# Will this change to a Trainium2 kernel pass its check?

The kernel runs 3 model parts in a row (internlm, longf, tinymoe) on the 8 cores of one Trainium2 chip. It is written with Tile and Bass and kept as a source tree under src/, which a build step joins into one file. The check builds it, runs it in the instruction-level simulator with the race detector on, and compares the outputs with a reference. The source before the change passes.

## The change

~~~diff
--- a/src/common/memory.py
+++ b/src/common/memory.py
@@ -7,5 +7,6 @@
 WORK = BIASES + 1792
 WORK_END = END
 EARLY = C
+LATE = C + 12_288
 GATHERED = D + 8192
 
--- a/src/longf/config.py
+++ b/src/longf/config.py
@@ -17,6 +17,6 @@
 SOURCE_CORES = 3
 NEAR = 96
 NEAR_TILES = 3
-BANK_COLUMNS = 512
+NEAR_PARTS = (512, 256)
 ROW_QKV, ROW_O, ROW_DOWN, ROWS = 0, 1, 2, 3
 
--- a/src/longf/loads.py
+++ b/src/longf/loads.py
@@ -1,7 +1,7 @@
 import concourse.bass as bass
 from src.common.stream import Load
 from src.common.types import P
-from src.longf.config import HALF, HEAD, HEADS, NEAR, OWN, ROW_DOWN, ROW_O, ROW_QKV, STEPS, WIDTH, WORKERS
+from src.longf.config import HALF, HEAD, HEADS, HIDDEN_STEPS, NEAR, OWN, ROW_DOWN, ROW_O, ROW_QKV, STEPS, WIDTH, WORKERS
 HEAD_COLUMNS = HEADS * HEAD
 def by_step(src):
     return src.rearrange("(s p) n -> p s n", p=P)
@@ -19,6 +19,8 @@
         tile = getattr(plan, name)
         yield Load(tile, tile[:], by_step(k.ins[f"longf_{name}"][:, :]))
 def norm_loads(k, plan):
+    for name, columns in (("b_up", slice(0, HIDDEN_STEPS)), ("b_down", slice(HIDDEN_STEPS, None))):
+        yield Load(plan.biases, plan.biases[:, columns], k.ins[f"longf_{name}"][:].rearrange("(s p) -> p s", p=P))
     for name, tile in plan.near_norm.items():
         yield Load(tile, tile[:], k.ins[f"longf_{name}"][:].unsqueeze(0).to_broadcast([NEAR, WIDTH]))
     for name, tile in plan.norm.items():
@@ -29,5 +31,4 @@
     for h in range(2):
         src = plan.x_rows[bass.ds(core * OWN, OWN), h * HALF : (h + 1) * HALF]
         yield Load(plan.x_own, plan.x_own[h * OWN : (h + 1) * OWN, :], src)
-    yield Load(plan.b_down, plan.b_down[:], k.ins["longf_b_down"][:].rearrange("(s p) -> s p", p=P))
 
--- a/src/longf/near.py
+++ b/src/longf/near.py
@@ -2,10 +2,11 @@
 from src.common.evac import copy
 from src.common.norms import add_parts, layer_norm
 from src.common.pe import chain, cut, flip
-from src.common.types import ALU, BF16, F32, FN, P
-from src.longf.config import BANK_COLUMNS, EPS, HIDDEN_STEPS, NEAR, ROW_DOWN, ROW_O, ROWS, STEPS, WIDTH, WINDOW, WORKERS
+from src.common.types import ALU, BF16, CORES, F32, FN, P
+from src.longf.config import EPS, HIDDEN_STEPS, NEAR, NEAR_PARTS, ROW_DOWN, ROW_O, ROWS, STEPS, WIDTH, WINDOW, WORKERS
 from src.longf.tokens import rows_of
-COLUMNS = (slice(0, BANK_COLUMNS), slice(BANK_COLUMNS, WIDTH))
+COLUMNS = (slice(0, NEAR_PARTS[0]), slice(NEAR_PARTS[0], WIDTH))
+BANKS = [NEAR, 2 * NEAR_PARTS[0]]
 def constants(k, plan):
     nc = k.nc
     for n, pick in enumerate(plan.picks):
@@ -14,11 +15,12 @@
     nc.gpsimd.memset(plan.near_mask[:], 0.0)
     keep(nc, plan.near_mask[:], 1, ALU.is_ge, WINDOW - 1, -2, MASKED)
     keep(nc, plan.near_mask[:], -1, ALU.is_ge, WINDOW + 1, 2, MASKED)
-def wide_chain(k, out, pairs, start, stop):
-    for columns in COLUMNS:
+    nc.gpsimd.tensor_scalar_mul(plan.eighth[:], plan.biases[:, HIDDEN_STEPS:], 1.0 / CORES)
+def wide_chain(k, out, pairs, start, stop, banks=COLUMNS):
+    for columns in banks:
         chain(k.nc, out[:, columns], [(lhsT, rhs[:, columns]) for lhsT, rhs in pairs], start=start, stop=stop)
 def begin_projection(k, plan, before):
-    out = plan.near_out = k.near.take("near_out", [NEAR, 2 * BANK_COLUMNS], F32)
+    out = plan.near_out = k.near.take("near_out", BANKS, F32)
     bias = (k.consts.row(ROW_O, ROWS, NEAR), plan.rows[:])
     wide_chain(k, out, [bias, *((pick[:], rows_of(before, n)) for n, pick in enumerate(plan.picks))], True, False)
 def norm(k, plan, out, z, which):
@@ -40,16 +42,17 @@
         chain(k.nc, bank[:, f, :], pairs, start=False, stop=f == HIDDEN_STEPS - 1)
     k.nc.scalar.activation(plan.near_hidden[:], bank[:], FN.Gelu_apprx_tanh)
 def begin_lower(k, plan):
-    out = plan.near_down = k.near.take("near_down", [NEAR, 2 * BANK_COLUMNS], F32)
+    out = plan.near_down = k.near.take("near_down", BANKS, F32)
     bias = (k.consts.row(ROW_DOWN, ROWS, NEAR, k.consts.eighth), plan.rows[:])
     wide_chain(k, out, [bias, (k.consts.eighth[:NEAR, :NEAR], plan.near_mid[:])], True, False)
 def lower(k, link, plan):
-    wide_chain(k, plan.near_down, [(plan.near_hidden[:, f, :], plan.w_down[:, f, :]) for f in range(HIDDEN_STEPS)], False, True)
-    half = WIDTH // 2
-    copy(k.nc, "dve", plan.near_part[:, :half], plan.near_down[:, :half])
-    copy(k.nc, "act", plan.near_part[:, half:], plan.near_down[:, half:WIDTH])
-    link.gather(plan.near_parts[:], plan.near_part[:], "R t c -> S t R c")
+    pairs = [(plan.near_hidden[:, f, :], plan.w_down[:, f, :]) for f in range(HIDDEN_STEPS)]
+    for columns, part, parts, engine in zip(COLUMNS, plan.near_part, plan.near_parts, ("act", "dve")):
+        wide_chain(k, plan.near_down, pairs, False, True, [columns])
+        copy(k.nc, engine, part[:], plan.near_down[:, columns])
+        link.gather(parts[:], part[:], "R t c -> S t R c")
 def finish(k, plan):
-    add_parts(k.nc, plan.near_sum[:], plan.near_parts[:])
+    for columns, parts in zip(COLUMNS, plan.near_parts):
+        add_parts(k.nc, plan.near_sum[:, columns], parts[:])
     norm(k, plan, plan.near_y[:], plan.near_sum[:], "m")
 
--- a/src/longf/own.py
+++ b/src/longf/own.py
@@ -23,16 +23,16 @@
     link.gather(plan.midT_all[:], plan.midT[:], "R p s t -> S p R s t")
 def lift(k, plan, f):
     bank = k.scores.take("hidden2", [P, TOKENS], F32)
-    bias = (plan.b_up[:], k.consts.ident[0:HIDDEN_STEPS, f : f + 1].to_broadcast([HIDDEN_STEPS, TOKENS]))
-    steps = [(plan.w_up[:, s, f * P : (f + 1) * P], plan.midT_all[:, :, s, :]) for s in range(STEPS)]
-    chain(k.nc, bank[:], [bias, *steps])
-    k.nc.scalar.activation(plan.hidden[:, f, :], bank[:], FN.Gelu_apprx_tanh)
+    chain(k.nc, bank[:], [(plan.w_up[:, s, f * P : (f + 1) * P], plan.midT_all[:, :, s, :]) for s in range(STEPS)])
+    k.nc.scalar.activation(plan.hidden[:, f, :], bank[:], FN.Gelu_apprx_tanh, bias=plan.biases[:, f : f + 1])
 def lower(k, plan, s):
     bank = k.scores.take("down2", [P, TOKENS], F32)
-    bias = (plan.b_down[:], k.consts.eighth[0:STEPS, s : s + 1].to_broadcast([STEPS, TOKENS]))
-    steps = [(plan.w_down[:, f, s * P : (s + 1) * P], plan.hidden[:, f, :]) for f in range(HIDDEN_STEPS)]
-    chain(k.nc, bank[:], [bias, *steps])
-    copy(k.nc, "act" if s % 2 else "dve", plan.part[:, :, s, :], bank[:].rearrange("p (r t) -> p r t", t=OWN))
+    chain(k.nc, bank[:], [(plan.w_down[:, f, s * P : (s + 1) * P], plan.hidden[:, f, :]) for f in range(HIDDEN_STEPS)])
+    sums, bias = bank[:].rearrange("p (r t) -> p r t", t=OWN), plan.eighth[:, s : s + 1]
+    if s % 2:
+        k.nc.scalar.activation(plan.part[:, :, s, :], sums, FN.Identity, bias=bias)
+    else:
+        k.nc.vector.tensor_scalar_add(plan.part[:, :, s, :], sums, bias)
 def scatter_parts(link, plan):
     link.scatter(plan.parts[:], plan.part[:].rearrange("p r s t -> p r (s t)"), "R p S c -> S p R c")
 def finish(k, link, plan):
--- a/src/longf/plan.py
+++ b/src/longf/plan.py
@@ -1,7 +1,7 @@
 from src.common.arena import D, Ring
-from src.common.memory import BIASES, EARLY, GATHERED, WEIGHTS2, WORK, WORK_END, X_OWN, Y_ALL
+from src.common.memory import BIASES, EARLY, GATHERED, LATE, WEIGHTS2, WORK, WORK_END, X_OWN, Y_ALL
 from src.common.types import BF16, CORES, F32, P
-from src.longf.config import HALF, HEADS, HIDDEN_STEPS, NEAR, NEAR_TILES, OWN, QKV, ROWS, STEPS, TILES, TOKENS, WIDTH
+from src.longf.config import HALF, HEADS, HIDDEN_STEPS, NEAR, NEAR_PARTS, NEAR_TILES, OWN, QKV, ROWS, STEPS, TILES, TOKENS, WIDTH
 class Plan:
     def __init__(self, k):
         a = k.arena
@@ -28,27 +28,29 @@
         self.near_mix = s.take("near_mix", [P, NEAR], BF16, "attn2-crit2")
         self.near_mix_all = s.take("near_mix_all", [P, CORES, NEAR], BF16, "attn2-crit2")
         self.mix_all = s.take("mix2_all", [P, CORES, OWN], BF16, "attn2-ffn2")
-        self.picks = [s.take("pick", [P, NEAR], BF16, "attn2-crit2") for _ in range(2)]
-        self.b_down = s.take("b_down", [STEPS, P], BF16, "attn2-ffn2")
         self.near_hidden = s.take("near_hidden", [P, HIDDEN_STEPS, NEAR], BF16, "crit2")
         self.weighted, self.flipped = {}, {}
     def _near(self, k):
-        s = k.area(EARLY, EARLY + 12_288)
+        s = k.area(EARLY, LATE)
         names = ("g_a", "b_a", "g_m", "b_m")
         self.near_norm = {n: s.take(f"near_{n}", [NEAR, WIDTH], BF16, "proj1-crit2") for n in names}
         self.norm = {n: s.take(n, [P, HALF], BF16, "proj1-ffn2") for n in names}
         self.x_own = s.take("x2_own", [P, HALF], BF16, "attn2-ffn2")
-        self.sum = s.take("sum2", [P, HALF], F32, "ffn2")
-        self.near_mask = s.take("near_mask", [NEAR, NEAR_TILES * P], BF16, "attn2-crit2")
-        s = k.area(Y_ALL, Y_ALL + 12_288)
+        self.near_mask = s.take("near_mask", [NEAR, NEAR_TILES * P], BF16, "proj1-crit2")
+        self.picks = [s.take("pick", [P, NEAR], BF16, "proj1-crit2") for _ in range(2)]
+        self.biases = s.take("biases", [P, HIDDEN_STEPS + STEPS], BF16, "proj1-ffn2")
+        self.eighth = s.take("b_down_eighth", [P, STEPS], F32, "proj1-ffn2")
+        s = k.area(LATE, LATE + 24_576)
         self.near_wide = s.take("near_wide", [NEAR, WIDTH], BF16, "crit2")
         self.near_mid = s.take("near_mid", [NEAR, WIDTH], BF16, "crit2")
         self.near_midT = s.take("near_midT", [P, STEPS, NEAR], BF16, "crit2")
-        self.near_part = s.take("near_part", [NEAR, WIDTH], BF16, "crit2")
+        self.near_part = [s.take("near_part", [NEAR, width], BF16, "crit2") for width in NEAR_PARTS]
         self.near_sum = s.take("near_sum", [NEAR, WIDTH], F32, "crit2")
+        s = k.area(Y_ALL, Y_ALL + 4096)
         self.near_y = s.take("near_y", [NEAR, WIDTH], BF16, "crit2-out")
         self.scratch = s.ring("scratch2", [P, 24], F32, 2, "crit2-ffn2")
-        self.near_parts = k.arena.sbuf("near_parts", [NEAR, CORES, WIDTH], BF16, GATHERED, "attn2-crit2")
+        s = k.area(GATHERED, GATHERED + 12_288)
+        self.near_parts = [s.take("near_parts", [NEAR, CORES, width], BF16, "attn2-crit2") for width in NEAR_PARTS]
     def _own(self, k):
         s = k.area(Y_ALL + 12_288, BIASES)
         self.part = s.take("part2", [P, CORES, STEPS, OWN], BF16, "ffn2")
@@ -58,6 +60,8 @@
         self.hidden = s.take("hidden2", [P, HIDDEN_STEPS, TOKENS], BF16, "ffn2")
         self.wide = s.take("wide2", [P, HALF], BF16, "ffn2")
         self.y = s.take("y2", [P, HALF], BF16, "ffn2")
+        s = k.area(X_OWN, Y_ALL)
+        self.sum = s.take("sum2", [P, HALF], F32, "ffn2")
         self.total = s.take("total2", [P, STEPS, OWN], BF16, "ffn2")
         s = k.area(GATHERED + 12_288, GATHERED + 28_672)
         self.midT_all = s.take("mid2T_all", [P, CORES, STEPS, OWN], BF16, "attn2-ffn2")
--- a/src/schedule.py
+++ b/src/schedule.py
@@ -46,9 +46,6 @@
     def internlm(self):
         k, p = self.k, self.one
         pool_core = k.nc.gpsimd.partition_id()
-        def project_out(i):
-            output1.project_out(k, self.link, p, i)
-            output1.store_output(k, p, i)
         return {
             "R": lambda i: tokens1.statistics(k, p, i, pool_core),
             "F": lambda i: tokens1.flip_tokens(k, p, i),
@@ -58,7 +55,8 @@
             "S": lambda i: attention1.weigh(k, p, i),
             "T": lambda i: attention1.flip_weights(k, p, i),
             "V": lambda i: attention1.mix_values(k, self.link, p, i),
-            "O": project_out,
+            "O": lambda i: output1.project_out(k, self.link, p, i),
+            "U": lambda i: output1.store_output(k, p, i),
         }
     def longf(self):
         k, p = self.k, self.two
@@ -66,7 +64,8 @@
             tokens2.keep_rows(k, p, self.one, j)
             tokens2.flip_tokens(k, p, self.one, j)
         def open_links():
-            self.connect([t[:] for t in (p.near_mix_all, p.near_parts, p.mix_all, p.midT_all, p.parts)] + [p.y_rows[:, :]], 6)
+            arrivals = (p.near_mix_all, *p.near_parts, p.mix_all, p.midT_all, p.parts)
+            self.connect([t[:] for t in arrivals] + [p.y_rows[:, :]], 7)
         group = attention2.near_group()
         tile = attention2.tile_group
         near_steps = (
@@ -111,9 +110,11 @@
     def tinymoe(self):
         k, p = self.k, self.three
         rows = self.two.near_y[:]
-        hidden = {}
+        sums, hidden = {}, {}
         def lift(x):
-            hidden[x] = experts3.lift(k, p, x)
+            sums[x] = experts3.lift(k, p, x)
+        def gate(x):
+            hidden[x] = experts3.gate(k, p, x, sums[x])
         def lower(x):
             if x == 0:
                 self.sums = experts3.output_banks(k)
@@ -133,6 +134,7 @@
             "Y": lambda x: self.k.stream.load(loads3.lower_loads(k, p, x)),
             "m": lambda n: token_steps[n](),
             "L": lift,
+            "A": gate,
             "D": lower,
             "Z": last,
         }
--- a/src/score.py
+++ b/src/score.py
@@ -1,22 +1,23 @@
 INTERNLM = """
-E0
+E0 C
 R0 F0 G0 R1 G1 J00 J01 F1 J02 J03
 J10 J11 K0 J12 S0 J13 F2 T0 R2
-J20 V0 J21 K1 J22 S1 J23 F3 T1 R3
-J30 V1 J31 K2 J32 S2 J33 F4 T2 R4 Y0 B
+J20 V0 J21 K1 J22 S1 J23 F3 T1 R3 B
+J30 V1 J31 K2 J32 S2 J33 F4 T2 R4 Y0 N E1 Y1
 J40 V2 J41 K3 J42 S3 J43 O1 T3
-V3 K4 S4 O2 O0 T4 V4
+V3 K4 S4 O2 O3 T4 V4
 """
 CROSSING = """
-C N X0 P0 O3 H0 X1 P1 H1 w0 O4 t0 v0 Q
+O0 X0 P0 H0 X1 P1 H1 w0 M
 """
 LONGF = """
-X2 P2 H2 a0 n0 w1 a1 a2 E1 Y1 E2
-t1 v1 X3 P3 H3 w2 w3 t2 v2 t3 v3 W o0
-n1 n2 n3 n4 n5 o1
-n6 o2
+X2 P2 H2 a0 n0 O4 Q a1 a2 t0 v0
+w1 t1 v1 X3 P3 H3 w2 w3
+n1 t2 v2 t3 v3 W o0
+n2 n3 n4 n5 o1
+n6 o2 U1 U2 U3 U4 U0 E2
 """
 TINYMOE = """
-M m0 m1 m2 L0 u0 u1 u2 D0 E3 Y3 d0 d1 d2 d3 d4 d5 o3 L1 D1 o4 Y2 E4 Y4 L2 D2 L3 D3 L4 D4 Z
+m0 m1 L0 m2 A0 L1 D0 A1 E3 Y3 u0 u1 u2 d0 d1 d2 d3 d4 d5 o3 L2 D1 A2 o4 Y2 E4 Y4 D2 L3 A3 L4 D3 A4 D4 Z
 """
 
--- a/src/tinymoe/experts.py
+++ b/src/tinymoe/experts.py
@@ -2,13 +2,15 @@
 from src.common.types import ALU, F32, FN, P
 from src.tinymoe.config import BANK_COLUMNS, EXPERTS, HIDDEN_STEPS, STEPS, TOKENS, WIDTH
 def lift(k, plan, x):
-    nc = k.nc
     sums = []
     for w in (plan.gate[x], plan.up[x]):
         bank = k.lifts.take("lift", [P, HIDDEN_STEPS, TOKENS], F32)
         for f in range(HIDDEN_STEPS):
-            chain(nc, bank[:, f, :], [(w[:, s, f * P : (f + 1) * P], plan.hT[:, s, :]) for s in range(STEPS)])
+            chain(k.nc, bank[:, f, :], [(w[:, s, f * P : (f + 1) * P], plan.hT[:, s, :]) for s in range(STEPS)])
         sums.append(bank)
+    return sums
+def gate(k, plan, x, sums):
+    nc = k.nc
     gated, lifted, hidden = plan.gated.take(), plan.lifted.take(), plan.hidden.take()
     wide = [P, HIDDEN_STEPS, TOKENS]
     nc.vector.tensor_tensor(gated[:], sums[0][:], plan.root[:].unsqueeze(1).to_broadcast(wide), ALU.mult)
--- a/src/tinymoe/plan.py
+++ b/src/tinymoe/plan.py
@@ -1,12 +1,12 @@
 from src.common.arena import A, B, C, D
-from src.common.memory import WORK, WORK_END
+from src.common.memory import WORK, WORK_END, Y_ALL
 from src.common.types import BF16, CORES, F32, P
 from src.tinymoe.config import COLUMNS, EXPERTS, HIDDEN, HIDDEN_STEPS, STEPS, TOKENS, WIDTH
 MATRIX = 12_288
 PLACES = (
     (A, "attn1-moe", A + 2 * MATRIX, "attn1-moe"),
     (B, "load-moe", B + 2 * MATRIX, "load-moe"),
-    (C + MATRIX, "proj1-moe2", C, "moe-moe2"),
+    (C + MATRIX, "moe-moe2", C, "moe-moe2"),
     (A, "moe2", A + 2 * MATRIX, "moe2"),
     (D, "moe-moe2", D + 2 * MATRIX, "moe-moe2"),
 )
@@ -20,8 +20,6 @@
             self.down.append(a.sbuf("down", [P, HIDDEN_STEPS, WIDTH], BF16, lower, lower_life))
         s = k.area(WORK, WORK_END)
         self.hT = s.take("hT", [P, STEPS, TOKENS], BF16, "moe-moe2")
-        self.gain = s.take("gain3", [P, STEPS], BF16, "moe-moe2")
-        self.gates = s.take("gates", [TOKENS, EXPERTS], BF16, "moe-moe2")
         self.mean_square = s.take("mean_square3", [TOKENS, 1], F32, "moe-moe2")
         self.scale = s.take("scale3", [TOKENS, 1], F32, "moe-moe2")
         self.high = s.take("high", [TOKENS, 1], BF16, "moe-moe2")
@@ -33,6 +31,9 @@
         self.lifted = s.ring("lifted", [P, HIDDEN_STEPS, TOKENS], F32, 2, "moe-moe2")
         self.hidden = s.ring("hidden3", [P, HIDDEN_STEPS, TOKENS], BF16, 2, "moe-moe2")
         self.junk = s.take("junk3", [TOKENS, WIDTH // 2], BF16, "moe-moe2")
+        s = k.area(Y_ALL - 256, Y_ALL)
+        self.gain = s.take("gain3", [P, STEPS], BF16, "attn2-moe2")
+        self.gates = s.take("gates", [TOKENS, EXPERTS], BF16, "attn2-moe2")
         s = k.area(B, B + 18_432)
         self.part = s.take("part3", [TOKENS, WIDTH], F32, "out")
         self.parts = s.take("parts3", [TOKENS, CORES, COLUMNS], F32, "out")
~~~

## Review

The change moves tiles, splits a gather and reorders the score. How does the schedule in src/schedule.py read the letters of the score?

~~~text
$ cat -n src/schedule.py | sed -n '1,80p'
1	import re
2	from contextlib import ExitStack
3	from src import score
4	from src.common.exchange import exchange
5	from src.common.program import Program
6	from src.internlm import attention as attention1
7	from src.internlm import loads as loads1
8	from src.internlm import output as output1
9	from src.internlm import qkv as qkv1
10	from src.internlm import tokens as tokens1
11	from src.internlm.config import STEPS as STEPS1
12	from src.internlm.config import TILES as TILES1
13	from src.internlm.plan import Plan as Plan1
14	from src.longf import attention as attention2
15	from src.longf import loads as loads2
16	from src.longf import near, own
17	from src.longf import qkv as qkv2
18	from src.longf import tokens as tokens2
19	from src.longf.plan import Plan as Plan2
20	from src.tinymoe import experts as experts3
21	from src.tinymoe import loads as loads3
22	from src.tinymoe import output as output3
23	from src.tinymoe import tokens as tokens3
24	from src.tinymoe.plan import Plan as Plan3
25	QUARTER = STEPS1 // 4
26	class Schedule:
27	    def __init__(self, k):
28	        self.k, self.core = k, k.nc.sync.partition_id()
29	        self.one, self.two, self.three = Plan1(k), Plan2(k), Plan3(k)
30	        self.links = ExitStack()
31	        self.link = None
32	        self.steps = self.internlm() | self.longf() | self.tinymoe()
33	    def connect(self, outs, sends):
34	        self.links.close()
35	        self.link = self.links.enter_context(exchange(self.k.tc, outs, sends))
36	    def play(self, words):
37	        for word in words.split():
38	            name, numbers = re.fullmatch(r"([A-Za-z])(\d*)", word).groups()
39	            self.steps[name](*map(int, numbers))
40	    def begin(self):
41	        k, one, two, three = self.k, self.one, self.two, self.three
42	        self.k.stream.load(loads1.first_loads(k, one))
43	        self.k.stream.load(loads1.late_loads(k, one))
44	        self.k.stream.load(loads2.weight_loads(k, two, self.core))
45	        self.connect([t[:] for t in one.mix_all + one.y_all], 2 * TILES1)
46	    def internlm(self):
47	        k, p = self.k, self.one
48	        pool_core = k.nc.gpsimd.partition_id()
49	        def project_out(i):
50	            output1.project_out(k, self.link, p, i)
51	            output1.store_output(k, p, i)
52	        return {
53	            "R": lambda i: tokens1.statistics(k, p, i, pool_core),
54	            "F": lambda i: tokens1.flip_tokens(k, p, i),
55	            "G": lambda c: tokens1.fold_gain(k, p, c),
56	            "J": lambda i, q: qkv1.project(k, p, i, range(q * QUARTER, (q + 1) * QUARTER)),
57	            "K": lambda i: qkv1.flip_heads(k, p, i),
58	            "S": lambda i: attention1.weigh(k, p, i),
59	            "T": lambda i: attention1.flip_weights(k, p, i),
60	            "V": lambda i: attention1.mix_values(k, self.link, p, i),
61	            "O": project_out,
62	        }
63	    def longf(self):
64	        k, p = self.k, self.two
65	        def flip_tokens(j):
66	            tokens2.keep_rows(k, p, self.one, j)
67	            tokens2.flip_tokens(k, p, self.one, j)
68	        def open_links():
69	            self.connect([t[:] for t in (p.near_mix_all, p.near_parts, p.mix_all, p.midT_all, p.parts)] + [p.y_rows[:, :]], 6)
70	        group = attention2.near_group()
71	        tile = attention2.tile_group
72	        near_steps = (
73	            lambda: near.begin_projection(k, p, self.one),
74	            lambda: near.end_projection(k, p),
75	            lambda: near.flip_mid(k, p),
76	            lambda: near.lift(k, p),
77	            lambda: near.begin_lower(k, p),
78	            lambda: near.lower(k, self.link, p),
79	            lambda: near.finish(k, p),
80	        )
~~~

The first 80 lines of src/schedule.py break off inside longf. What do the remaining letters run, above all the near steps, the feed-forward steps and the tinymoe steps?

~~~text
$ cat -n src/schedule.py | sed -n '81,145p'
81	        near_attention = (
82	            lambda: attention2.weigh(k, p, group),
83	            lambda: attention2.flip_weights(k, p, group),
84	            lambda: (attention2.mix_values(k, p, group, p.near_mix[:]), attention2.gather_near(self.link, p)),
85	        )
86	        own_steps = (
87	            lambda: attention2.scatter_own(self.link, p),
88	            lambda: own.project(k, p),
89	            lambda: own.gather_mid(k, self.link, p),
90	            lambda: own.scatter_parts(self.link, p),
91	            lambda: (own.finish(k, self.link, p), own.store_output(k, p)),
92	        )
93	        return {
94	            "C": lambda: k.consts.late(),
95	            "N": lambda: near.constants(k, p),
96	            "X": flip_tokens,
97	            "P": lambda j: qkv2.project(k, p, j),
98	            "H": lambda j: qkv2.flip_heads(k, p, j),
99	            "Q": open_links,
100	            "B": lambda: self.k.stream.load(loads2.norm_loads(k, p)),
101	            "W": lambda: self.k.stream.load(loads2.own_loads(k, p, self.core)),
102	            "w": lambda j: attention2.weigh(k, p, tile(j)),
103	            "t": lambda j: attention2.flip_weights(k, p, tile(j)),
104	            "v": lambda j: attention2.mix_values(k, p, tile(j), p.mix[:, j * 128 : (j + 1) * 128]),
105	            "a": lambda n: near_attention[n](),
106	            "n": lambda n: near_steps[n](),
107	            "o": lambda n: own_steps[n](),
108	            "u": lambda f: own.lift(k, p, f),
109	            "d": lambda s: own.lower(k, p, s),
110	        }
111	    def tinymoe(self):
112	        k, p = self.k, self.three
113	        rows = self.two.near_y[:]
114	        hidden = {}
115	        def lift(x):
116	            hidden[x] = experts3.lift(k, p, x)
117	        def lower(x):
118	            if x == 0:
119	                self.sums = experts3.output_banks(k)
120	            experts3.lower(k, p, x, hidden[x], self.sums)
121	        def last():
122	            output3.partial(k, p, self.sums, rows)
123	            self.connect([p.parts[:], p.y_all[:]], 2)
124	            output3.reduce(k, self.link, p)
125	        token_steps = (
126	            lambda: tokens3.flip_tokens(k, p, rows),
127	            lambda: tokens3.scales(k, p, rows),
128	            lambda: tokens3.factors(k, p),
129	        )
130	        return {
131	            "M": lambda: self.k.stream.load(loads3.small_loads(k, p)),
132	            "E": lambda x: self.k.stream.load(loads3.lift_loads(k, p, x)),
133	            "Y": lambda x: self.k.stream.load(loads3.lower_loads(k, p, x)),
134	            "m": lambda n: token_steps[n](),
135	            "L": lift,
136	            "D": lower,
137	            "Z": last,
138	        }
139	def run(tc, ins, outs, stack):
140	    with tc.manual_schedule():
141	        s = Schedule(Program(tc, ins, outs, stack))
142	        s.begin()
143	        for words in (score.INTERNLM, score.CROSSING, score.LONGF, score.TINYMOE):
144	            s.play(words)
145	        s.links.close()
~~~

Which longf tiles lie in which area of src/longf/plan.py and for which phases before the change?

~~~text
$ cat -n src/longf/plan.py | sed -n '1,67p'
1	from src.common.arena import D, Ring
2	from src.common.memory import BIASES, EARLY, GATHERED, WEIGHTS2, WORK, WORK_END, X_OWN, Y_ALL
3	from src.common.types import BF16, CORES, F32, P
4	from src.longf.config import HALF, HEADS, HIDDEN_STEPS, NEAR, NEAR_TILES, OWN, QKV, ROWS, STEPS, TILES, TOKENS, WIDTH
5	class Plan:
6	    def __init__(self, k):
7	        a = k.arena
8	        s = k.area(WEIGHTS2, X_OWN)
9	        self.w_qkv = s.take("w2_qkv", [P, STEPS, QKV], BF16, "load-attn2")
10	        self.w_o = s.take("w2_o", [P, STEPS, WIDTH], BF16, "load-ffn2")
11	        self.w_up = s.take("w2_up", [P, STEPS, HIDDEN_STEPS * P], BF16, "load-ffn2")
12	        self.w_down = s.take("w2_down", [P, HIDDEN_STEPS, WIDTH], BF16, "load-ffn2")
13	        s = k.area(BIASES, WORK)
14	        self.rows = s.take("rows", [ROWS, WIDTH], BF16, "load-ffn2")
15	        self.b_up = s.take("b_up", [HIDDEN_STEPS, P], BF16, "load-ffn2")
16	        self._attention(k)
17	        self._near(k)
18	        self._own(k)
19	    def _attention(self, k):
20	        s = k.area(WORK, WORK_END)
21	        self.xT = s.ring("x2T", [P, STEPS, P], BF16, 2, "attn2")
22	        self.qkv = s.take("qkv2", [P, TILES, QKV], BF16, "attn2-crit2")
23	        self.qkT = s.take("qk2T", [P, 2, TOKENS], BF16, "attn2-crit2")
24	        self.weights = s.ring("weights2", [P, 3, P], BF16, 2, "attn2-crit2")
25	        self.weightsT = s.ring("weights2T", [P, 3, P], BF16, 2, "attn2-crit2")
26	        self.small = s.ring("small2", [P, 4, HEADS], F32, 4, "attn2-crit2")
27	        self.mix = s.take("mix2", [P, TOKENS], BF16, "attn2-ffn2")
28	        self.near_mix = s.take("near_mix", [P, NEAR], BF16, "attn2-crit2")
29	        self.near_mix_all = s.take("near_mix_all", [P, CORES, NEAR], BF16, "attn2-crit2")
30	        self.mix_all = s.take("mix2_all", [P, CORES, OWN], BF16, "attn2-ffn2")
31	        self.picks = [s.take("pick", [P, NEAR], BF16, "attn2-crit2") for _ in range(2)]
32	        self.b_down = s.take("b_down", [STEPS, P], BF16, "attn2-ffn2")
33	        self.near_hidden = s.take("near_hidden", [P, HIDDEN_STEPS, NEAR], BF16, "crit2")
34	        self.weighted, self.flipped = {}, {}
35	    def _near(self, k):
36	        s = k.area(EARLY, EARLY + 12_288)
37	        names = ("g_a", "b_a", "g_m", "b_m")
38	        self.near_norm = {n: s.take(f"near_{n}", [NEAR, WIDTH], BF16, "proj1-crit2") for n in names}
39	        self.norm = {n: s.take(n, [P, HALF], BF16, "proj1-ffn2") for n in names}
40	        self.x_own = s.take("x2_own", [P, HALF], BF16, "attn2-ffn2")
41	        self.sum = s.take("sum2", [P, HALF], F32, "ffn2")
42	        self.near_mask = s.take("near_mask", [NEAR, NEAR_TILES * P], BF16, "attn2-crit2")
43	        s = k.area(Y_ALL, Y_ALL + 12_288)
44	        self.near_wide = s.take("near_wide", [NEAR, WIDTH], BF16, "crit2")
45	        self.near_mid = s.take("near_mid", [NEAR, WIDTH], BF16, "crit2")
46	        self.near_midT = s.take("near_midT", [P, STEPS, NEAR], BF16, "crit2")
47	        self.near_part = s.take("near_part", [NEAR, WIDTH], BF16, "crit2")
48	        self.near_sum = s.take("near_sum", [NEAR, WIDTH], F32, "crit2")
49	        self.near_y = s.take("near_y", [NEAR, WIDTH], BF16, "crit2-out")
50	        self.scratch = s.ring("scratch2", [P, 24], F32, 2, "crit2-ffn2")
51	        self.near_parts = k.arena.sbuf("near_parts", [NEAR, CORES, WIDTH], BF16, GATHERED, "attn2-crit2")
52	    def _own(self, k):
53	        s = k.area(Y_ALL + 12_288, BIASES)
54	        self.part = s.take("part2", [P, CORES, STEPS, OWN], BF16, "ffn2")
55	        self.mid = s.take("mid2", [P, HALF], BF16, "ffn2")
56	        self.midT = s.take("mid2T", [P, STEPS, OWN], BF16, "ffn2")
57	        s = k.area(D + 1536, GATHERED)
58	        self.hidden = s.take("hidden2", [P, HIDDEN_STEPS, TOKENS], BF16, "ffn2")
59	        self.wide = s.take("wide2", [P, HALF], BF16, "ffn2")
60	        self.y = s.take("y2", [P, HALF], BF16, "ffn2")
61	        self.total = s.take("total2", [P, STEPS, OWN], BF16, "ffn2")
62	        s = k.area(GATHERED + 12_288, GATHERED + 28_672)
63	        self.midT_all = s.take("mid2T_all", [P, CORES, STEPS, OWN], BF16, "attn2-ffn2")
64	        s = k.area(D + 28_672, D + 36_864)
65	        self.parts = s.take("parts2", [P, CORES, STEPS * OWN], BF16, "attn2-ffn2")
66	        self.x_rows = k.nc.dram_tensor("x2_rows", [TOKENS, WIDTH], BF16)
67	        self.y_rows = k.nc.dram_tensor("y2_rows", [TOKENS, WIDTH], BF16)
~~~

The schedule imports exchange, and the change raises the count given to connect from 6 to 7. In exchange.py, what does that count govern, and does a seventh send fit?

~~~text
$ cat -n src/common/exchange.py | sed -n '1,18p'
1	from contextlib import contextmanager
2	from src.common.types import CHIP
3	class Exchange:
4	    def __init__(self, handle):
5	        self.handle, self.used = handle, 0
6	    def _send(self, out, src, **pattern):
7	        sem = self.handle.sems[self.used]
8	        self.used += 1
9	        got = self.handle.remote_dma_broadcast_einops(out, src, remote_sem=sem, **pattern)
10	        self.handle.wait_inc(sem, got, acquire=[out])
11	    def gather(self, out, src, pattern, **sizes):
12	        self._send(out, src, repeat=pattern, sizes=sizes)
13	    def scatter(self, out, src, pattern, **sizes):
14	        self._send(out, src, rearrange=pattern, sizes=sizes)
15	@contextmanager
16	def exchange(tc, outs, sends, stream=None):
17	    with tc.collective(replica_groups=CHIP, shared_outs=outs, sems=sends, stream=stream) as handle:
18	        yield Exchange(handle)
~~~

The change puts sum2 at X_OWN, and gain3 and then gates in an area that starts at Y_ALL - 256. What do the pages say about tiles at one offset?

~~~text
$ grep -rnE 'overlap|offset=|manual_schedule|release' docs
(library or docs, not printed)
~~~

The pages grep pointed to docs/trainium-docs/programming-models/02-tile.md, lines 48 to 61, on tiles placed by offset. What happens when a tile is read after an overlapping tile has been written?

~~~text
$ cat -n docs/trainium-docs/programming-models/02-tile.md | sed -n '25,100p'
(library or docs, not printed)
~~~

The page answers that a first write waits for the last use of earlier tiles on its bytes. M now stands before X2, P2, H2, a0, n0 and O4. In attention.py of longf, which engines and which ring slots do weigh, flip_weights and mix_values use?

~~~text
$ cat -n src/longf/attention.py | sed -n '1,57p'
1	from dataclasses import dataclass
2	from src.common.evac import copy
3	from src.common.pe import chain, flip
4	from src.common.softmax import softmax
5	from src.common.types import BF16, F32, P
6	from src.longf.config import HEAD, HEADS, NEAR, NEAR_TILES, SCALE, TILES
7	@dataclass(frozen=True)
8	class Group:
9	    queries: slice
10	    count: int
11	    keys: range
12	def near_group():
13	    return Group(slice(1, 2 * NEAR, 2), NEAR, range(NEAR_TILES))
14	def tile_group(j):
15	    return Group(slice(j * P, (j + 1) * P), P, range(max(0, j - 1), min(TILES, j + 2)))
16	def masks(k, plan, group):
17	    if group.count == NEAR:
18	        return [(0, plan.near_mask)]
19	    own = group.queries.start // P
20	    return [(n * P, k.consts.since if key < own else k.consts.upto) for n, key in enumerate(group.keys) if key != own]
21	def score(k, plan, group, h):
22	    width = len(group.keys) * P
23	    out = k.scores.take("score2", [group.count, width], F32)
24	    mine = slice(h * HEAD, (h + 1) * HEAD)
25	    keys = plan.qkT[mine, 1, group.keys[0] * P : (group.keys[-1] + 1) * P]
26	    k.nc.tensor.matmul(out[:], lhsT=plan.qkT[mine, 0, group.queries], rhs=keys, start=True, stop=False)
27	    adds = masks(k, plan, group)
28	    for last, (at, mask) in enumerate(adds, 1):
29	        pair = (k.consts.ident[: group.count, : group.count], mask[:])
30	        chain(k.nc, out[:, at : at + mask.shape[-1]], [pair], start=False, stop=last == len(adds))
31	    return out
32	def weigh(k, plan, group):
33	    scores = [score(k, plan, group, h)[:] for h in range(HEADS)]
34	    tiles = plan.weighted[group] = [plan.weights.take() for _ in range(HEADS)]
35	    flat = [t[: group.count].rearrange("t j r -> t (j r)")[:, : len(group.keys) * P] for t in tiles]
36	    softmax(k.nc, flat, scores, SCALE, plan.small.take()[: group.count])
37	def flip_weights(k, plan, group):
38	    turned = []
39	    for h, engine in enumerate(("dve", "act")):
40	        bank = k.flips.take("flip", [P, len(group.keys), group.count], BF16)
41	        weights = plan.weighted[group][h]
42	        flip(k.nc, bank, [weights[: group.count, n, :] for n in range(len(group.keys))], k.consts.ident)
43	        turned.append(plan.weightsT.take())
44	        copy(k.nc, engine, turned[h][:, : len(group.keys), : group.count], bank[:])
45	    plan.weighted[group] = turned
46	def mix_values(k, plan, group, out):
47	    sums = k.sums.take("mix2", [P, group.count], F32)
48	    for h in range(HEADS):
49	        at = 2 * HEADS * HEAD + h * HEAD
50	        turned = plan.weighted[group][h]
51	        pairs = [(plan.qkv[:, key, at : at + HEAD], turned[:, n, : group.count]) for n, key in enumerate(group.keys)]
52	        chain(k.nc, sums[h * HEAD : (h + 1) * HEAD, :], pairs)
53	    copy(k.nc, "act", out, sums[:])
54	def gather_near(link, plan):
55	    link.gather(plan.near_mix_all[:], plan.near_mix[:], "R e t -> S e R t")
56	def scatter_own(link, plan):
57	    link.scatter(plan.mix_all[:], plan.mix[:], "R e (S t) -> S e R t")
~~~

Which lines in the programming-model pages speak of manual_schedule, done= and shared_outs?

~~~text
$ grep -rnE 'manual_schedule|done=|shared_outs|Deadlock detected' docs/trainium-docs/programming-models
(library or docs, not printed)
~~~

manual_schedule keeps written order on each engine (02-tile.md line 184). The attention lines show a new hazard: weigh takes HEADS slots of the two-slot ring weights2, and now w0 and a0 both precede a1 and t0. What is HEADS?

~~~text
$ cat -n src/longf/config.py | sed -n '1,21p'
1	TOKENS = 512
2	WIDTH = 768
3	TILES = TOKENS // 128
4	HEAD = 64
5	HEADS = 2
6	WORKERS = 6
7	STEPS = WIDTH // 128
8	QKV = 3 * HEADS * HEAD
9	HIDDEN = 3072
10	HIDDEN_STEPS = HIDDEN // 8 // 128
11	OWN = TOKENS // 8
12	HALF = WIDTH // 2
13	SCALE = 0.125
14	EPS = 1e-5
15	WINDOW = 128
16	FIRST_TILE = 1
17	SOURCE_CORES = 3
18	NEAR = 96
19	NEAR_TILES = 3
20	BANK_COLUMNS = 512
21	ROW_QKV, ROW_O, ROW_DOWN, ROWS = 0, 1, 2, 3
~~~

For the weights2 hazard, which engine in softmax.py first writes the weight tiles, and from which operands?

~~~text
$ cat -n src/common/softmax.py | sed -n '1,12p'
1	from src.common.types import ALU, FN, FREE
2	def softmax(nc, weights, scores, scale, small):
3	    low, bias, total, inverse = (small[:, n, :] for n in range(4))
4	    for n, score in enumerate(scores):
5	        nc.vector.reduce_max(low[:, n : n + 1], score, axis=FREE, negate=True)
6	    nc.vector.tensor_single_scalar(bias, low, scale, ALU.mult)
7	    for n, score in enumerate(scores):
8	        one = slice(n, n + 1)
9	        nc.scalar.activation(weights[n], score, FN.Exp, bias=bias[:, one], scale=scale, accum_out=total[:, one])
10	    nc.vector.reciprocal(inverse, total)
11	    for n in range(len(scores)):
12	        nc.vector.tensor_scalar_mul(weights[n], weights[n], inverse[:, n : n + 1])
~~~

In pe.py, does flip run on the tensor engine with the weight tile as operand, so that both a1 and t0 stand in the order of that engine?

~~~text
$ cat -n src/common/pe.py | sed -n '1,11p'
1	from math import prod
2	from src.common.types import P
3	def chain(nc, out, pairs, start=True, stop=True):
4	    pairs = list(pairs)
5	    for n, (lhsT, rhs) in enumerate(pairs):
6	        nc.tensor.matmul(out, lhsT=lhsT, rhs=rhs, start=start and n == 0, stop=stop and n == len(pairs) - 1)
7	def flip(nc, out, blocks, ident):
8	    for n, block in enumerate(blocks):
9	        nc.tensor.transpose(out[: prod(block.shape[1:]), n, :], block, ident[: block.shape[0], : block.shape[0]])
10	def cut(ap, width=P):
11	    return [ap[:, at : at + width] for at in range(0, ap.shape[-1], width)]
~~~

The pages grep pointed to 02-tile.md lines 184 and 206 on manual_schedule. Does the text there keep written order on each engine, and does a slot freed only by a later instruction of that engine stop the build?

~~~text
$ cat -n docs/trainium-docs/programming-models/02-tile.md | sed -n '180,210p'
(library or docs, not printed)
~~~

The config gives HEADS 2, softmax writes the weights on the scalar engine, flip transposes on the tensor engine, and 02-tile.md lines 184 and 206 keep written order on each engine and name the deadlock. Does the check stop on the wait between a0, a1 and t0?

## Verdict

1. The change reorders src/score.py, moves tiles and splits the near gather. The risk that weighs most is the ring weights2. src/longf/plan.py line 24 gives it two slots; weigh (src/longf/attention.py line 34) takes HEADS = 2 slots, so each weigh takes the whole ring.
2. Before: w0 O4 t0 v0 Q, then a0. t0's transposes free w0's slots before a1 on the tensor engine. Likewise w1 follows a0, and a1 comes before t1.
3. Now: w0 M X2 P2 H2 a0 n0 O4 Q a1 a2 t0. a0's scalar Exp (softmax.py line 9) writes over w0's two tiles, so by 02-tile.md line 48 it waits for their last use, the transposes of t0. Under manual_schedule (line 184) those stand on the tensor engine behind a1's transposes, which read a0's weights. a0 waits for t0, t0 for a1, a1 for a0: a cycle. Line 206 asks for a written order that can be run, and names the deadlock for an instruction whose pool slot is freed by nothing but a later instruction of its own engine; this cycle runs across engines, and the build likely stops on it too.
4. Seven sends match seven semaphores: a2, o0, n5 twice, o2, o3, o4.
5. Open: the BF16 activation bias. It does not undo the cycle.

Forecast: deadlock.

## The check

~~~text
tile_stack_internlm_longf_tinymoe.py: 35 modules, 1107 lines
E   concourse.bass_interp.DeadlockException: Deadlock detected!
E   Tile gates_108_220 (needed by I-2642, InstRemoteWaitInc from src/common/stream.py:19) is waiting for a slot of tag 'gates_108' (without tag= or offset=, a tile's tag is its name) of pool 'arena' (bufs=1); live tiles on the bytes of that tag's free slots: x_own_24_136.
E   Tile weights2_235_1302 (needed by I-1308, InstActivation from src/common/softmax.py:9) is waiting for a slot of tag 'weights2_235' (without tag= or offset=, a tile's tag is its name) of pool 'arena' (bufs=1); live tiles on the bytes of that tag's free slots: weights2_226_1254.
E   Tile gain3_107_219 (needed by I-2647, InstRemoteWaitInc from src/common/stream.py:19) is waiting for a slot of tag 'gain3_107' (without tag= or offset=, a tile's tag is its name) of pool 'arena' (bufs=1); live tiles on the bytes of that tag's free slots: x_own_24_136.
E   If tiles on the same bytes must be live at the same time, give one of them other bytes, for example with offset= or a larger ring window.
Core 0 deadlocked waiting for tile slot gates_108_220 (space=SB, bytes=4096, tag=Some("gates_108_arena_97")) in I-2642
Core 0 deadlocked waiting for tile slot weights2_235_1302 (space=SB, bytes=98304, tag=Some("weights2_235_arena_97")) in I-1308
Core 0 deadlocked waiting for tile slot gain3_107_219 (space=SB, bytes=4096, tag=Some("gain3_107_arena_97")) in I-2647
(cores stuck: [0]; every core's waits and its program are in check.log)
1 failed
~~~

## Finding the cause

The check confirms a deadlock on weights2_235, gates_108 and gain3_107. Does check.log show whether the stuck O4 stands behind the scalar Exp of a0, so that the two M loads are only consequences?

~~~text
$ grep -rnE 'weights2_2|x_own_24|gates_108|gain3_107|waiting|blocked|stuck' check.log
3:Core 0, ins I-2643, InstNoOp from src/common/stream.py:19 deadlocked waiting for instruction I-2642, InstRemoteWaitInc from src/common/stream.py:19 to start in instruction I-2643
4:Core 0, ins I-1266, BassTileCriticalSection from src/common/stream.py:19 deadlocked waiting for instruction I-2642, InstRemoteWaitInc from src/common/stream.py:19 to start in instruction I-1266
5:Core 0, ins I-1266, BassTileCriticalSection from src/common/stream.py:19 deadlocked waiting for instruction I-2643, InstNoOp from src/common/stream.py:19 to start in instruction I-1266
6:Core 0, ins I-1268, InstRemoteWaitInc from src/common/stream.py:19 deadlocked waiting for instruction I-2642, InstRemoteWaitInc from src/common/stream.py:19 to complete in instruction I-1268
7:Core 0, ins I-1268, InstRemoteWaitInc from src/common/stream.py:19 deadlocked waiting for instruction I-1266, BassTileCriticalSection from src/common/stream.py:19 to start in instruction I-1268
8:Core 0, ins I-2644, InstNoOp from src/common/stream.py:19 deadlocked waiting for instruction I-1266, BassTileCriticalSection from src/common/stream.py:19 to start in instruction I-2644
9:Core 0, ins I-2644, InstNoOp from src/common/stream.py:19 deadlocked waiting for instruction I-1268, InstRemoteWaitInc from src/common/stream.py:19 to start in instruction I-2644
10:Core 0, ins I-2645, InstRemoteWaitInc from src/common/stream.py:19 deadlocked waiting for instruction I-1268, InstRemoteWaitInc from src/common/stream.py:19 to complete in instruction I-2645
11:Core 0, ins I-2645, InstRemoteWaitInc from src/common/stream.py:19 deadlocked waiting for instruction I-2644, InstNoOp from src/common/stream.py:19 to start in instruction I-2645
12:Core 0, ins I-2648, InstNoOp from src/common/stream.py:19 deadlocked waiting for instruction I-2644, InstNoOp from src/common/stream.py:19 to start in instruction I-2648
13:Core 0, ins I-2648, InstNoOp from src/common/stream.py:19 deadlocked waiting for instruction I-2647, InstRemoteWaitInc from src/common/stream.py:19 to start in instruction I-2648
14:Core 0, ins I-1270, BassTileCriticalSection from src/common/stream.py:19 deadlocked waiting for instruction I-2647, InstRemoteWaitInc from src/common/stream.py:19 to start in instruction I-1270
15:Core 0, ins I-1270, BassTileCriticalSection from src/common/stream.py:19 deadlocked waiting for instruction I-2648, InstNoOp from src/common/stream.py:19 to start in instruction I-1270
16:Core 0, ins I-1272, InstRemoteWaitInc from src/common/stream.py:19 deadlocked waiting for instruction I-2647, InstRemoteWaitInc from src/common/stream.py:19 to complete in instruction I-1272
17:Core 0, ins I-1272, InstRemoteWaitInc from src/common/stream.py:19 deadlocked waiting for instruction I-1270, BassTileCriticalSection from src/common/stream.py:19 to start in instruction I-1272
[cut]
~~~

U1 frees the bytes of scratch2 that n1 writes; its store is on sync, and the score writes it after n5 and o2. Which lines of lib/concourse/tile.py name the engine that issues remote_dma_broadcast_einops?

~~~text
$ grep -rnE 'def remote_dma_broadcast|def wait_inc|engine: |issuing engine|gpsimd\.remote|\.gpsimd\.' lib/concourse/tile.py
(library or docs, not printed)
~~~

The log answers that O4's add (I-1338) stands behind a0's multiply (I-1312), and the gates and gain loads wait for x_own; tile.py line 989 puts the broadcast on gpsimd, and line 797 the wait_inc on a semaphore that is not a kept one. Does placing t0 and v0 before a0 remove the cycle and all three messages?

The message names weights2_235, needed by the Exp at src/common/softmax.py:9, with weights2_226 still live. The ring weights2 has two slots (src/longf/plan.py line 24), and each weigh takes HEADS = 2. The new LONGF line puts a0 and a1 before t0. The Exp of a0 waits for the transposes of t0 to free the tiles of w0; on the tensor engine those stand behind the transposes of a1 (I-1344 in check.log), which wait for a0's multiply I-1311. The messages on gates_108 and gain3_107 follow from this: their bytes are x_own's, last read by the add of O4 (I-1338), which waits on the vector engine behind a0's I-1312. The change in src/score.py that moved t0 v0 behind a1 a2 set it off.

~~~diff
--- a/src/score.py
+++ b/src/score.py
@@ -11,7 +11,7 @@
 O0 X0 P0 H0 X1 P1 H1 w0 M
 """
 LONGF = """
-X2 P2 H2 a0 n0 O4 Q a1 a2 t0 v0
+X2 P2 H2 t0 v0 a0 n0 O4 Q a1 a2
 w1 t1 v1 X3 P3 H3 w2 w3
 n1 t2 v2 t3 v3 W o0
 n2 n3 n4 n5 o1
~~~

The build should order every instruction and the three slot messages should disappear, because t0 frees the slots before a0 takes them and O4 can then release x_own. The kernel likely passes on all 8 cores; the BF16 bias of the activation and the late U stores were not tested before.

~~~text
tile_stack_internlm_longf_tinymoe.py: 35 modules, 1107 lines
Relative error of output 0 in the simulator: 3.731e-03
Relative error of output 1 in the simulator: 7.224e-03
Relative error of output 2 in the simulator: 8.282e-03
1 passed
~~~

## Why

In the changed src/score.py, w0 and a0 both weigh before a1, and a1 stands before t0. Each weigh takes HEADS = 2 tiles from the two-slot ring weights2 (src/longf/plan.py). The Exp of a0 therefore waited for t0's transposes to free w0's tiles; on the tensor engine these stand behind a1's transposes, which need a0's weights. The build's deadlock named weights2_235, and also gates_108 and gain3_107, waiting for x_own, which O4's add reads behind a0's multiplies on the vector engine. Moving only t0 v0 before a0 cleared all three messages, and the kernel passed.

With this two-slot ring, the orders that flipped the groups in the order of weighing passed, while the one that weighed w0 before a0 but flipped a0's weights first deadlocked.

Read before the verdict: src/schedule.py:1-80, src/schedule.py:81-145, src/longf/plan.py:1-67, src/common/exchange.py:1-18, docs/trainium-docs/programming-models/02-tile.md:25-100, src/longf/attention.py:1-57, src/longf/config.py:1-21, src/common/softmax.py:1-12, src/common/pe.py:1-11, docs/trainium-docs/programming-models/02-tile.md:180-210.
